# Will this change to a Trainium2 kernel pass its check?

The kernel runs 3 model parts in a row (loftr, wavlm, wan) on the 8 cores of one Trainium2 chip. It is written with Tile and Bass and kept as a source tree under src/, which a build step joins into one file. The check builds it, runs it in the instruction-level simulator with the race detector on, and compares the outputs with a reference. The source before the change passes.

## The change

~~~diff
--- a/src/common/collect.py
+++ b/src/common/collect.py
@@ -1,19 +1,22 @@
 from src.common.arena import Buf
-from src.common.kernel import BF16, P
+from src.common.kernel import BF16, CORES, P
 from src.common.matmul import chunks, transpose
 def plan(name, own, kt, first, last):
-    return [Buf(f"{name}_rowsout", (own, kt * P), BF16, first, last), Buf(f"{name}_all", (own, 8, kt * P), BF16, first, last)]
-def collect(k, name, y, bulk=True):
+    rows = Buf(f"{name}_rowsout", (own, kt * P), BF16, first, last)
+    return [rows, Buf(f"{name}_all", (own, CORES - 1, kt * P), BF16, first, last)]
+def collect(k, name, y, stream="zero"):
     kt, own = y.shape[1], y.shape[2]
-    rows, every = k.tile(f"{name}_rowsout"), k.tile(f"{name}_all")
+    rows, others = k.tile(f"{name}_rowsout"), k.tile(f"{name}_all")
     for a, n in chunks(kt, 8):
         ps = k.banks.tile([own, n * P], BF16, "rows")
         for i in range(n):
             transpose(k, ps[:, i * P : (i + 1) * P], y[:, a + i, :])
         k.nc.scalar.copy(out=rows[:, a * P : (a + n) * P], in_=ps[:])
-    k.exchange.gather(every[:], rows[:], "R p c -> S p R c", bulk)
+    k.exchange.to_zero(others[:], rows[:], stream)
 def store(k, name, out, cuts=None):
-    every = k.tile(f"{name}_all")
-    for rows, mine in cuts or [(slice(0, out.shape[0]), slice(0, every.shape[0]))]:
-        k.nc.sync.dma_start(out=out[rows, :].rearrange("(r c) f -> c r f", r=8), in_=every[mine])
+    mine, others = k.tile(f"{name}_rowsout"), k.tile(f"{name}_all")
+    for rows, own in cuts or [(slice(0, out.shape[0]), slice(0, mine.shape[0]))]:
+        dst = out[rows, :].rearrange("(r c) f -> c r f", r=CORES)
+        k.nc.sync.dma_start(out=dst[:, 0, :], in_=mine[own], cond=k.zero)
+        k.nc.sync.dma_start(out=dst[:, 1:, :], in_=others[own], cond=k.zero)
 
--- a/src/common/exchange.py
+++ b/src/common/exchange.py
@@ -1,5 +1,9 @@
 from contextlib import contextmanager
-from src.common.kernel import EVERY
+from concourse import mybir
+from concourse.libnrt import PhysicalAddress, get_dma_mask_from_physical, logical_to_physical_core_id
+from src.common.kernel import CORES, EVERY
+NODE = 128
+ARMS = 2 * NODE
 def gathering(dst, src, pattern):
     return dst, src, {"repeat": pattern}
 def scattering(dst, src, pattern):
@@ -25,8 +29,24 @@
         with self.round([t[0] for t in transfers], bulk) as r:
             for t in transfers:
                 r.send(t)
+        return r.cc.last_trigger
     def gather(self, dst, src, pattern, bulk=False):
-        self.together(gathering(dst, src, pattern), bulk=bulk)
+        return self.together(gathering(dst, src, pattern), bulk=bulk)
     def scatter(self, dst, src, pattern):
-        self.together(scattering(dst, src, pattern))
+        return self.together(scattering(dst, src, pattern))
+    def to_zero(self, dst, src, stream="zero"):
+        with self.k.tc.collective(replica_groups=EVERY, shared_outs=[dst], sems=1, stream=stream) as cc:
+            for arm in self.k.tc.SwitchCoreId([mybir.EngineType.Pool], n=ARMS):
+                rank = arm.logical % CORES
+                first = arm.logical - rank
+                there, mask = self._route(first, rank, arm.node_id_4)
+                if rank:
+                    cc.remote_dma(dst[:, rank - 1], src, remote_sem=cc.sems[0], pid=there.pnc, routing_id=there.rid, dma_engine_mask=mask)
+                else:
+                    cc.wait_entry_barrier(synchronizes=[dst])
+                    total = sum(self._route(first, r, arm.node_id_4)[1].bit_count() for r in range(1, CORES))
+                    cc.wait_inc(cc.sems[0], total, acquire=[dst])
+    def _route(self, first, rank, node):
+        here, there = (logical_to_physical_core_id(core, node) for core in (first + rank, first))
+        return PhysicalAddress.from_phys(there, node_id=node), get_dma_mask_from_physical(here, there)
 
--- a/src/common/kernel.py
+++ b/src/common/kernel.py
@@ -10,7 +10,7 @@
     def __init__(self, tc, ins, outs):
         self.tc, self.nc, self.ins, self.outs = tc, tc.nc, ins, outs
         self.pid = self.nc.sync.partition_id()
-        self.odd = self.pid % 2
+        self.odd, self.zero = self.pid % 2, self.pid == 0
         self.arena = self.banks = self.spare = self.stream = self.exchange = self.consts = None
     def tile(self, name):
         return self.arena.tile(name)
--- a/src/common/qkv.py
+++ b/src/common/qkv.py
@@ -8,16 +8,14 @@
     _, stationary, kts, t = plain(copy)
     return lambda i, a, n: h[:, a // c : (a + n) // c, i, :], stationary, kts, t
 def feature_tile(k, h, w, col, evacuate):
-    (moving, _, kts, t), first = h, None
+    moving, _, kts, t = h
     for a, n in chunks(t, 512):
         ps = k.banks.tile([P, n], F32, "qk")
         for i in range(kts):
             x = moving(i, a, n)
             out = ps[:] if len(x.shape) == 2 else ps[:].rearrange("p (r c) -> p r c", r=x.shape[1])
-            one = k.nc.tensor.matmul(out, w[:, i, col : col + P], x, start=i == 0, stop=i == kts - 1)
-            first = first or one
+            k.nc.tensor.matmul(out, w[:, i, col : col + P], x, start=i == 0, stop=i == kts - 1)
         evacuate(a, ps)
-    return first
 def values(k, h, w, col, d, bias, out):
     _, stationary, kts, t = h
     wide = d + d // 2
--- a/src/common/tokenmlp.py
+++ b/src/common/tokenmlp.py
@@ -1,17 +1,15 @@
 from src.common.fmnorm import down
 from src.common.kernel import ACT, ALU, F32, P
 def project(k, pairs_of, n_tiles, t, done):
-    per, first = 512 // t, None
+    per = 512 // t
     for a in range(0, n_tiles, per):
         m = min(per, n_tiles - a)
         ps = k.banks.tile([P, m, t], F32, "proj")
         for i in range(m):
             pairs = list(pairs_of(a + i))
             for j, (lhsT, rhs) in enumerate(pairs):
-                one = k.nc.tensor.matmul(ps[:, i, :], lhsT, rhs, start=j == 0, stop=j == len(pairs) - 1)
-                first = first or one
+                k.nc.tensor.matmul(ps[:, i, :], lhsT, rhs, start=j == 0, stop=j == len(pairs) - 1)
         done(a, ps)
-    return first
 def cols(w, kt, n):
     return w[:, kt, n * P : (n + 1) * P]
 def gelu_into(k, pre, hid, bias):
--- a/src/loftr/attention.py
+++ b/src/loftr/attention.py
@@ -38,5 +38,5 @@
     send, got = k.tile("l_send"), k.tile("l_got")
     k.nc.vector.tensor_copy(out=send[:, :, 0:HEAD], in_=ps[:, 0:512].rearrange("p (s c) -> p s c", c=HEAD))
     k.nc.vector.tensor_copy(out=send[:, :, HEAD:], in_=ps[:, 512:T].rearrange("p (s c) -> p s c", c=TAIL))
-    k.exchange.scatter(got[:], send[:], "R p S c -> S p R c")
+    return k.exchange.scatter(got[:], send[:], "R p S c -> S p R c")
 
--- a/src/loftr/plan.py
+++ b/src/loftr/plan.py
@@ -9,10 +9,10 @@
     b = [
         *(Buf(f"l_in{i}", (P, KT * P), BF16, "first", "l.norm") for i in range(TILES)),
         Buf("l_n", (P, TILES, KT * P), BF16, "l.norm", "l.norm"),
-        Buf("l_own", (OWN, KT * P), BF16, "first", "l.norm"),
+        Buf("l_own", (OWN, KT * P), BF16, "start", "l.norm"),
         Buf("l_hT", (P, KT, T), BF16, "l.norm", "l.qkv"),
         Buf("l_res", (P, KT, OWN), F32, "l.norm", "l.proj"),
-        Buf("l_wqkv", (P, KT, 2 * D + 2 * D + WIDE), BF16, "first", "l.qkv"),
+        Buf("l_wqkv", (P, KT, 2 * D + 2 * D + WIDE), BF16, "start", "l.qkv"),
         Buf("l_bv", (1, WIDE), BF16, "first", "l.qkv"),
         Buf("l_low", (P, T), F32, "l.qkv", "l.qkv"),
         Buf("l_exp", (P, T), F32, "l.qkv", "l.qkv"),
@@ -32,10 +32,10 @@
         Buf("l_pre", (P, HIDDEN // P, OWN), F32, "l.mlp", "l.mlp"),
         Buf("l_hid", (P, HIDDEN // P, OWN), BF16, "l.mlp", "l.mlp"),
         Buf("l_y", (P, KT, HEAD), BF16, "l.mlp", "w.proj"),
-        Buf("l_yall", (P, KT, OWN), BF16, "l.mlp", "w.qkv"),
+        Buf("l_yall", (P, KT, OWN), BF16, "l.mlp", "w.attn"),
     ]
     b += tokennorm.plan("l_ln", TILES, "l.norm") + attend.plan("l", TILES, D, "l.attn") + fmnorm.plan("l_ln2", KT, OWN, "l.proj")
-    b += collect.plan("l", OWN, KT, "l.mlp", "w.proj")
+    b += collect.plan("l", OWN, KT, "w.attn", "w.mlp")
     return b + vectors.plan("l", 64, "first", "l.norm", "l.mlp")
 def x_rows(i):
     return lambda k, t: [(t[:], k.ins["loftr_x"][i * P : (i + 1) * P, :])]
--- a/src/loftr/tail.py
+++ b/src/loftr/tail.py
@@ -10,9 +10,8 @@
     def done(a, ps):
         span = slice(a, a + ps.shape[1])
         k.nc.vector.tensor_tensor(out=x1[:, span, :], in0=ps[:], in1=k.tile("l_res")[:, span, :], op=ALU.add)
-    first = tokenmlp.project(k, pairs, KT, OWN, done)
+    tokenmlp.project(k, pairs, KT, OWN, done)
     fmnorm.layernorm(k, "l_ln2", x1[:], k.tile("l_h2")[:], EPS, cols["g_m"], cols["b_m"])
-    return first
 def mlp(k, cols):
     h, wup, wdn, hid = k.tile("l_h2"), k.tile("l_wup"), k.tile("l_wdn"), k.tile("l_hid")
     x1, y, every = k.tile("l_x1"), k.tile("l_y"), k.tile("l_yall")
@@ -28,7 +27,7 @@
             k.nc.vector.tensor_tensor(out=out, in0=ps[:, :, cut], in1=x1[:, span, cut], op=ALU.add)
     tokenmlp.project(k, lambda n: ((tokenmlp.cols(wdn, i, n), hid[:, i, :]) for i in range(HIDDEN // P)), KT, OWN, done)
 def hand_over(k):
-    k.exchange.gather(k.tile("w_xT")[:], k.tile("l_y")[:], "R p k c -> S p R k c")
+    return k.exchange.gather(k.tile("w_xT")[:], k.tile("l_y")[:], "R p k c -> S p R k c")
 def output(k):
     every = k.tile("l_yall")
     k.nc.gpsimd.tensor_copy(out=every[:, :, 0:HEAD], in_=k.tile("l_y")[:])
--- a/src/main.py
+++ b/src/main.py
@@ -10,7 +10,7 @@
         spec |= {f"wan_w_{c}": (None, PAIR), f"wan_b_{c}": (PAIR,)}
     for c in ("g_qn", "g_kn", "g_ckn"):
         spec[f"wan_{c}"] = (PAIR,)
-    spec |= {"wan_w_mod": (None, ALL), "wan_b_mod": (ALL,), "wan_w_up": (None, ALL), "wan_b_up": (ALL,)}
+    spec |= {"wan_w_up": (None, ALL), "wan_b_up": (ALL,)}
     spec |= {"wan_w_down": (ALL, None), "wan_mem": ("hbm", None)}
     spec["wavlm_pos_bias"] = (PAIR, None)
     return spec
--- a/src/schedule.py
+++ b/src/schedule.py
@@ -39,74 +39,84 @@
     k.stream.at("first")
     k.l_cols = cols = l_plan.columns(k)
     headsplit.value_row(k, "l_bv", k.ins["loftr_b_v"], l_plan.D)
-    k.w_cols, k.n_cols = w_plan.columns(k), n_plan.columns(k)
-    headsplit.value_row(k, "w_bv", k.ins["wavlm_b_v"], w_plan.D)
-    headsplit.value_row(k, "n_bv", k.ins["wan_b_v"], n_plan.D)
-    k.stream.small("n_bcv", [(k.tile("n_bcv")[:], k.ins["wan_b_cv"].rearrange("(o n) -> o n", o=1))])
     k.stream.at("start")
     stage(k)
     l_norm.run(k, cols.turn())
     stage(k)
     l_attention.project(k, cols)
     stage(k)
-    l_attention.run(k)
+    gate = l_attention.run(k)
     stage(k)
-    warm(k, 12)
-    k.stream.at("l.proj", l_tail.project(k, cols))
+    warm(k, 16)
+    k.stream.at("l.proj", gate)
+    k.w_cols, k.n_cols = w_plan.columns(k), n_plan.columns(k)
+    headsplit.value_row(k, "w_bv", k.ins["wavlm_b_v"], w_plan.D)
+    headsplit.value_row(k, "n_bv", k.ins["wan_b_v"], n_plan.D)
+    k.stream.small("n_bcv", [(k.tile("n_bcv")[:], k.ins["wan_b_cv"].rearrange("(o n) -> o n", o=1))])
+    l_tail.project(k, cols)
     stage(k)
     l_tail.mlp(k, cols)
-    l_tail.hand_over(k)
+    k.gate = l_tail.hand_over(k)
 def wavlm(k):
+    stage(k)
     cols = k.w_cols.turn()
     k.n_cols.turn()
-    l_tail.output(k)
     w_tail.residual(k, cols)
     n_modulation.silu(k, k.n_cols)
     stage(k)
+    warm(k, 20)
+    k.stream.at("w.qkv", k.gate)
+    w_attention.project(k, cols)
+    stage(k)
+    l_tail.output(k)
+    gate = w_attention.run(k)
+    stage(k)
+    k.stream.at("w.proj", gate)
+    n_modulation.make(k, k.n_cols, 0)
     warm(k, 12)
-    k.stream.at("w.qkv", w_attention.project(k, cols))
-    stage(k)
-    w_attention.run(k)
-    stage(k)
-    l_tail.store_output(k)
-    n_modulation.make(k, k.n_cols)
-    stage(k)
-    warm(k, 4)
-    k.stream.at("w.proj", w_tail.project(k, cols))
+    w_tail.project(k, cols)
     stage(k)
     w_tail.mlp(k, cols)
     stage(k)
-    n_modulation.derive(k, k.n_cols)
+    n_modulation.derive_first(k)
+    l_tail.store_output(k)
     n_weights.effective(k)
-    n_tail.first_norm(k)
-    stage(k)
-    n_weights.biases(k, k.n_cols)
+    k.gate = n_tail.first_norm(k)
 def wan(k):
     cols = k.n_cols
     stage(k)
-    w_tail.output(k)
+    n_weights.biases(k, cols)
+    warm(k, 16)
     stage(k)
-    k.stream.at("n.qkv", n_attention.project(k))
+    k.stream.at("n.qkv", k.gate)
+    gate = n_attention.project(k)
     n_rope.tables(k)
     stage(k)
+    k.stream.at("n.rope", gate)
     n_memory.make(k, cols)
     stage(k)
-    k.stream.at("n.rope", n_attention.normalize(k))
+    n_attention.normalize(k)
     n_memory.share(k)
     stage(k)
-    n_attention.run(k)
+    w_tail.output(k)
+    n_modulation.make(k, cols, 1)
+    gate = n_attention.run(k)
+    stage(k)
+    k.stream.at("n.proj", gate)
+    n_modulation.derive_others(k, cols)
+    n_tail.residual(k)
+    n_memory.scale(k)
+    warm(k, 16)
+    n_tail.project(k)
     stage(k)
     w_tail.store_output(k)
-    n_memory.scale(k)
-    stage(k)
-    warm(k, 8)
-    k.stream.at("n.proj", n_tail.project(k))
     n_tail.queries(k, cols)
     stage(k)
     n_cross.run(k)
     stage(k)
     n_tail.output(k, cols)
     stage(k)
+    warm(k, 8)
     n_mlp.up(k, cols)
     stage(k)
     n_mlp.down_parts(k)
--- a/src/wan/attention.py
+++ b/src/wan/attention.py
@@ -7,29 +7,27 @@
 def project(k):
     h, w = qkv.gathered(k, k.tile("n_nT"), k.tile("n_nP")), k.tile("n_weff")
     bias, gain, sums = k.tile("n_bias"), k.tile("n_gain"), k.tile("n_sums")
-    firsts = []
     for i in range(4):
         one = slice(i, i + 1)
         def evacuate(a, ps):
             k.nc.scalar.activation(out=k.tile(f"n_sq{i}")[:], in_=ps[:], func=ACT.Square, bias=bias[:, one])
             k.nc.vector.tensor_scalar(out=k.tile(f"n_raw{i}")[:], in0=ps[:], scalar1=bias[:, one], scalar2=gain[:, one], op0=ALU.add, op1=ALU.mult)
-        firsts.append(qkv.feature_tile(k, h, w, i * P, evacuate))
+        qkv.feature_tile(k, h, w, i * P, evacuate)
     for i in (0, 1):
         ps = k.banks.tile([1, T], F32, "sums")
         k.nc.tensor.matmul(ps[:], k.consts.ones[:, 0:1], k.tile(f"n_sq{2 * i}")[:], start=True, stop=False)
         k.nc.tensor.matmul(ps[:], k.consts.half, k.tile(f"n_sq{2 * i + 1}")[:], start=False, stop=True)
         k.nc.vector.tensor_copy(out=sums[:, i, :], in_=ps[:])
-    k.exchange.gather(k.tile("n_sumall")[:], sums[:], "R p i c -> S (R p) i c")
+    trigger = k.exchange.gather(k.tile("n_sumall")[:], sums[:], "R p i c -> S (R p) i c")
     qkv.values(k, h, w, 4 * D, D, k.tile("n_bveff")[:], k.tile("n_v"))
-    return firsts[0]
+    return trigger
 def normalize(k):
-    every, root, firsts = k.tile("n_sumall"), k.tile("n_root"), []
+    every, root = k.tile("n_sumall"), k.tile("n_root")
     for i in (0, 1):
         ps = k.banks.tile([P, T], F32, "root")
-        firsts.append(k.nc.tensor.matmul(ps[:], k.consts.ones8, every[:, i, :], start=True, stop=True))
+        k.nc.tensor.matmul(ps[:], k.consts.ones8, every[:, i, :], start=True, stop=True)
         inv_root(k, root[:, i, :], ps[:], F, EPS)
     rope.turn(k, root)
-    return firsts[0]
 def run(k):
     probs = (k.tile("n_p0"), k.tile("n_p1"))
     for slot in (0, 1):
@@ -47,5 +45,5 @@
     for name, cols in (("A", slice(0, D)), ("B", slice(D, WIDE))):
         send = k.tile(f"n_send{name}")
         k.nc.scalar.copy(out=send[:], in_=attend.turned(k, out, cols, "turn")[:])
-    k.exchange.together(*(scattering(k.tile(f"n_got{s}")[:], k.tile(f"n_send{s}")[:], "R p (S c) -> S p R c") for s in "AB"))
+    return k.exchange.together(*(scattering(k.tile(f"n_got{s}")[:], k.tile(f"n_send{s}")[:], "R p (S c) -> S p R c") for s in "AB"))
 
--- a/src/wan/config.py
+++ b/src/wan/config.py
@@ -3,7 +3,7 @@
 KT, HALF, TILES, WIDE = F // P, F // P // 2, T // P, D + D // 2
 EPS, SCALE = 1e-6, 0.088388348
 OWN = T // CORES
-MODS = 6 * KT // CORES
+MODS = 2 * KT // CORES, 4 * KT // CORES
 UP = HIDDEN // CORES
 UP_TILES = [(a, min(P, UP - a)) for a in range(0, UP, P)]
 GROUP = 3
--- a/src/wan/mlp.py
+++ b/src/wan/mlp.py
@@ -36,6 +36,6 @@
             k.nc.tensor.matmul(ps[:], k.consts.eye, got[:, j, r], start=r == 0, stop=r == 7)
         k.nc.vector.tensor_tensor(out=t[:, span, :], in0=ps[:], in1=down(gate[:, span], OWN), op=ALU.mult)
         k.nc.vector.tensor_tensor(out=y[:, span, :], in0=t[:, span, :], in1=x2[:, span, :], op=ALU.add)
-    collect(k, "n", y[:], bulk=False)
+    collect(k, "n", y[:])
     store(k, "n", k.outs[2])
 
--- a/src/wan/modulation.py
+++ b/src/wan/modulation.py
@@ -2,24 +2,26 @@
 from src.wan.config import GATE1, GATE2, KT, MODS, SCALE1, SCALE2, SHIFT1
 def silu(k, cols):
     k.nc.scalar.activation(out=k.tile("n_silu")[:], in_=cols["cond"], func=ACT.Silu)
-def make(k, cols):
-    w, s, own = k.tile("n_wmod"), k.tile("n_silu"), k.tile("n_modown")
-    ps = k.spare.tile([P, MODS], F32, "mod")
-    for c in range(MODS):
+def make(k, cols, group):
+    w, s, own = k.tile(f"n_wmod{group}"), k.tile("n_silu"), k.tile(f"n_modown{group}")
+    n = MODS[group]
+    ps = k.spare.tile([P, n], F32, "mod")
+    for c in range(n):
         for i in range(KT):
             k.nc.tensor.matmul(ps[:, c : c + 1], w[:, i, c * P : (c + 1) * P], s[:, i : i + 1], start=i == 0, stop=i == KT - 1)
-    k.nc.vector.tensor_tensor(out=own[:], in0=ps[:], in1=cols["b_mod"], op=ALU.add)
-    k.exchange.gather(k.tile("n_mod")[:], own[:], "R p c -> S p R c")
+    k.nc.vector.tensor_tensor(out=own[:], in0=ps[:], in1=cols[f"b_mod{group}"], op=ALU.add)
+    k.exchange.gather(k.tile(f"n_mod{group}")[:], own[:], "R p c -> S p R c", bulk=True)
 def mod(k, which):
-    return k.tile("n_mod")[:].rearrange("p r c -> p (r c)")[:, which * KT : (which + 1) * KT]
+    group, at = (0, which) if which < 2 else (1, which - 2)
+    return k.tile(f"n_mod{group}")[:].rearrange("p r c -> p (r c)")[:, at * KT : (at + 1) * KT]
 GAIN1, GAIN2, BIAS1, BIAS2 = range(4)
 def derived(k, which):
-    return k.tile("n_modx")[:, which, :]
-def derive(k, cols):
-    v = k.nc.vector
-    for which, src in ((GAIN1, SCALE1), (GAIN2, SCALE2)):
-        v.tensor_scalar(out=derived(k, which), in0=mod(k, src), scalar1=1.0, scalar2=None, op0=ALU.add)
+    return k.tile(f"n_modx{which}")[:]
+def derive_first(k):
+    k.nc.vector.tensor_scalar(out=derived(k, GAIN1), in0=mod(k, SCALE1), scalar1=1.0, scalar2=None, op0=ALU.add)
+    k.nc.vector.tensor_copy(out=k.tile("n_shift")[:], in_=mod(k, SHIFT1))
+def derive_others(k, cols):
+    k.nc.vector.tensor_scalar(out=derived(k, GAIN2), in0=mod(k, SCALE2), scalar1=1.0, scalar2=None, op0=ALU.add)
     for which, gate, bias in ((BIAS1, GATE1, "b_o"), (BIAS2, GATE2, "b_down")):
-        v.tensor_tensor(out=derived(k, which), in0=mod(k, gate), in1=cols[bias], op=ALU.mult)
-    v.tensor_copy(out=k.tile("n_shift")[:], in_=mod(k, SHIFT1))
+        k.nc.vector.tensor_tensor(out=derived(k, which), in0=mod(k, gate), in1=cols[bias], op=ALU.mult)
 
--- a/src/wan/plan.py
+++ b/src/wan/plan.py
@@ -1,3 +1,4 @@
+from concourse import bass
 from src.common import attend, collect, fmnorm, headsplit, softmax, vectors
 from src.common.arena import Buf
 from src.common.kernel import BF16, F32, P
@@ -7,16 +8,19 @@
 QKV = 4 * D + WIDE
 def early():
     return [
-        Buf("n_wmod", (P, KT, MODS * P), BF16, "l.proj", "w.proj"),
-        Buf("n_silu", (P, KT), BF16, "w.qkv", "w.proj"),
-        Buf("n_modown", (P, MODS), F32, "w.proj", "w.proj"),
-        Buf("n_mod", (P, 8, MODS), F32, "w.proj", "n.out"),
-        Buf("n_modx", (P, 4, KT), F32, "w.proj", "n.out"),
+        Buf("n_wmod0", (P, KT, MODS[0] * P), BF16, "w.qkv", "w.proj"),
+        Buf("n_wmod1", (P, KT, MODS[1] * P), BF16, "n.rope", "n.attn"),
+        Buf("n_silu", (P, KT), BF16, "w.qkv", "n.attn"),
+        Buf("n_modown0", (P, MODS[0]), F32, "w.proj", "w.mlp"),
+        Buf("n_modown1", (P, MODS[1]), F32, "n.attn", "n.proj"),
+        Buf("n_mod0", (P, 8, MODS[0]), F32, "w.proj", "n.qkv"),
+        Buf("n_mod1", (P, 8, MODS[1]), F32, "n.attn", "n.out"),
+        *(Buf(f"n_modx{i}", (P, KT), F32, "n.attn" if i else "w.proj", "n.out") for i in range(4)),
         Buf("n_shift", (P, KT), BF16, "w.proj", "n.qkv"),
         Buf("n_mem", (P, KT * P), BF16, "w.proj", "n.rope"),
         Buf("n_memT", (P, KT, P), BF16, "n.rope", "n.rope"),
         Buf("n_wck", (P, KT, GROUP * D), BF16, "w.proj", "n.rope"),
-        Buf("n_wcv", (P, KT, GROUP * D), BF16, "w.proj", "n.rope"),
+        Buf("n_wcv", (P, KT, GROUP * D), BF16, "n.qkv", "n.rope"),
         Buf("n_bcv", (1, GROUP * D), BF16, "first", "n.rope"),
         Buf("n_bv", (1, WIDE), BF16, "first", "n.qkv"),
         Buf("n_bveff", (1, WIDE), BF16, "w.mlp", "n.qkv"),
@@ -63,11 +67,11 @@
 def tail():
     pairs = HEADS // 2
     return [
-        Buf("n_woA", (D, 8, F), BF16, "n.qkv", "n.proj"),
+        Buf("n_woA", (D, 8, F), BF16, "n.rope", "n.proj"),
         Buf("n_woB", (D // 2, 8, F), BF16, "n.rope", "n.proj"),
         Buf("n_wcq", (P, KT, F), BF16, "n.rope", "n.proj"),
         Buf("n_wco", (P, KT, F), BF16, "n.proj", "n.co"),
-        Buf("n_res", (P, KT, OWN), F32, "n.qkv", "n.proj"),
+        Buf("n_res", (P, KT, OWN), F32, "n.attn", "n.proj"),
         Buf("n_x1", (P, KT, OWN), F32, "n.proj", "n.co"),
         Buf("n_x1b", (P, KT, OWN), BF16, "n.proj", "n.proj"),
         Buf("n_cqraw", (P, KT, OWN), F32, "n.proj", "n.cross"),
@@ -92,6 +96,11 @@
     ] + fmnorm.plan("n_ln1", HALF, OWN, "w.mlp") + fmnorm.plan("n_ln2", KT, OWN, "n.co") + collect.plan("n", OWN, KT, "n.out", "n.out")
 def buffers():
     return early() + attention() + tail() + vectors.plan("n", 104, "first", "w.qkv", "n.out")
+def mod_slice(k, group):
+    n = MODS[group] * P
+    return bass.ds(k.pid * n + (2 * F if group else 0), n)
+def mod_columns(k, tile, group):
+    return [(tile[:], k.ins["wan_w_mod"][:, mod_slice(k, group)].rearrange("(kt p) c -> p kt c", p=P))]
 def loads():
     def rows(name):
         return lambda k, t: [(t[:], k.ins[name].rearrange("(kt p) c -> p kt c", p=P))]
@@ -100,7 +109,7 @@
     def down_rows(k, t):
         return [(t[0:n, i, :], k.ins["wan_w_down"][a : a + n, :]) for i, (a, n) in enumerate(UP_TILES)]
     return [
-        Load("n_wmod", rows("wan_w_mod")),
+        Load("n_wmod0", lambda k, t: mod_columns(k, t, 0)),
         Load("n_wraw", lambda k, t: headsplit.weight_pieces(k, t, D, *(k.ins[f"wan_w_{c}"] for c in "qkv"))),
         Load("n_trig", trig),
         Load("n_mem", lambda k, t: [(t[:], k.ins["wan_mem"][:, :])]),
@@ -108,6 +117,7 @@
         Load("n_wcv", rows("wan_w_cv")),
         Load("n_woA", lambda k, t: headsplit.head_rows(t[:], k.ins["wan_w_o"], D)),
         Load("n_woB", lambda k, t: headsplit.half_rows(t[:], k.ins["wan_w_o"], D)),
+        Load("n_wmod1", lambda k, t: mod_columns(k, t, 1)),
         Load("n_wcq", rows("wan_w_cq")),
         Load("n_wco", rows("wan_w_co")),
         Load("n_wup", rows("wan_w_up")),
@@ -116,7 +126,8 @@
 def columns(k):
     i = k.ins
     parts = [("cond", whole(i["wan_cond"].rearrange("o f -> (o f)")))]
-    parts += [(c, whole(i[f"wan_{c}"])) for c in ("b_mod", "b_o", "b_cq", "g_cqn", "b_co", "b_down", "b_up", "b_ck", "g_ckn")]
+    parts += [(c, whole(i[f"wan_{c}"])) for c in ("b_o", "b_cq", "g_cqn", "b_co", "b_down", "b_up", "b_ck", "g_ckn")]
+    parts += [(f"b_mod{g}", [(0, MODS[g] * P, i["wan_b_mod"][mod_slice(k, g)])]) for g in (0, 1)]
     parts += [(c, headsplit.columns(k, i[f"wan_{c}"], D, "q")) for c in ("b_q", "b_k", "g_qn", "g_kn")]
     return vectors.Columns(k, "n", parts)
 
--- a/src/wan/tail.py
+++ b/src/wan/tail.py
@@ -5,9 +5,11 @@
 from src.wan.config import EPS, F, GATE1, HALF, KT, OWN, SCALE, SENDS, SHIFT2
 from src.wan.modulation import BIAS1, GAIN2, derived, mod
 def first_norm(k):
+    y = k.tile("w_y")
+    fmnorm.layernorm(k, "n_ln1", y[:], k.tile("n_n")[:], EPS, xb=y[:])
+    return k.exchange.gather(k.tile("n_nT")[:], k.tile("n_n")[:], "R p k c -> S p R k c")
+def residual(k):
     y, res = k.tile("w_y"), k.tile("n_res")
-    fmnorm.layernorm(k, "n_ln1", y[:], k.tile("n_n")[:], EPS, xb=y[:])
-    k.exchange.gather(k.tile("n_nT")[:], k.tile("n_n")[:], "R p k c -> S p R k c")
     for half in (0, 1):
         span = slice(half * HALF, (half + 1) * HALF)
         k.nc.gpsimd.tensor_tensor(out=res[:, span, :], in0=y[:], in1=down(derived(k, BIAS1)[:, span], OWN), op=ALU.add)
@@ -22,7 +24,7 @@
         k.nc.vector.tensor_tensor(out=x1[:, span, :], in0=ps[:], in1=down(gate[:, span], OWN), op=ALU.mult)
         k.nc.vector.tensor_tensor(out=x1[:, span, :], in0=x1[:, span, :], in1=res[:, span, :], op=ALU.add)
         k.nc.scalar.copy(out=k.tile("n_x1b")[:, span, :], in_=x1[:, span, :])
-    return tokenmlp.project(k, pairs, KT, OWN, done)
+    tokenmlp.project(k, pairs, KT, OWN, done)
 def queries(k, cols):
     x, w, raw, sq, r, q = (k.tile(n) for n in ("n_x1b", "n_wcq", "n_cqraw", "n_cqsq", "n_cqr", "n_cq"))
     def done(a, ps):
@@ -42,5 +44,5 @@
     tokenmlp.project(k, lambda n: [(tokenmlp.cols(w, i, n), mix[:, i, :]) for i in range(KT)], KT, OWN, done)
     fmnorm.layernorm(k, "n_ln2", x2[:], k.tile("n_h")[:], EPS, derived(k, GAIN2), mod(k, SHIFT2))
     per, every, own = KT // SENDS, k.tile("n_hT"), k.tile("n_h")
-    k.exchange.together(*(gathering(every[:, i], own[:, i * per : (i + 1) * per, :], "R p k c -> S p R k c") for i in range(SENDS)))
+    return k.exchange.together(*(gathering(every[:, i], own[:, i * per : (i + 1) * per, :], "R p k c -> S p R k c") for i in range(SENDS)))
 
--- a/src/wavlm/attention.py
+++ b/src/wavlm/attention.py
@@ -7,10 +7,9 @@
         k.nc.vector.tensor_scalar(out=k.tile("w_q")[:], in0=ps[:], scalar1=cols["b_q"], scalar2=SCALE, op0=ALU.add, op1=ALU.mult)
     def k_out(a, ps):
         k.nc.vector.tensor_scalar(out=k.tile("w_k")[:], in0=ps[:], scalar1=cols["b_k"], scalar2=None, op0=ALU.add)
-    first = qkv.feature_tile(k, h, w, 0, q_out)
+    qkv.feature_tile(k, h, w, 0, q_out)
     qkv.feature_tile(k, h, w, 2 * D, k_out)
     qkv.values(k, h, w, 4 * D, D, k.tile("w_bv")[:], k.tile("w_v"))
-    return first
 def run(k):
     q, kk, bias = k.tile("w_q"), k.tile("w_k"), k.tile("w_hankel")
     flip, probs = k.consts.flip, (k.tile("w_p0"), k.tile("w_p1"))
@@ -38,5 +37,5 @@
     ps = attend.turned(k, out, slice(0, WIDE), "turn")
     send, got = k.tile("w_send"), k.tile("w_got")
     k.nc.vector.tensor_copy(out=send[:], in_=ps[:])
-    k.exchange.scatter(got[:], send[:], "R p (S c) -> S p R c")
+    return k.exchange.scatter(got[:], send[:], "R p (S c) -> S p R c")
 
--- a/src/wavlm/plan.py
+++ b/src/wavlm/plan.py
@@ -31,11 +31,11 @@
         Buf("w_y", (P, KT, OWN), BF16, "w.mlp", "n.proj"),
     ]
     for i in range(UP_PARTS):
-        b.append(Buf(f"w_wup{i}", (P, KT, HIDDEN // UP_PARTS), BF16, "w.qkv", "w.mlp"))
+        b.append(Buf(f"w_wup{i}", (P, KT, HIDDEN // UP_PARTS), BF16, ("l.proj", "l.proj", "w.qkv")[i], "w.mlp"))
     for i in range(DOWN_PARTS):
-        b.append(Buf(f"w_wdn{i}", (P, HIDDEN // P, KT * P // DOWN_PARTS), BF16, "w.proj", "w.mlp"))
+        b.append(Buf(f"w_wdn{i}", (P, HIDDEN // P, KT * P // DOWN_PARTS), BF16, ("w.qkv", "w.proj", "w.proj")[i], "w.mlp"))
     b += attend.plan("w", TILES, D, "w.attn") + softmax.plan("w", TILES, "w.attn") + fmnorm.plan("w_ln1", KT, OWN, "w.proj")
-    b += fmnorm.plan("w_ln2", KT, OWN, "w.mlp") + collect.plan("w", OWN, KT, "n.qkv", "n.proj")
+    b += fmnorm.plan("w_ln2", KT, OWN, "w.mlp") + collect.plan("w", OWN, KT, "n.attn", "n.proj")
     return b + vectors.plan("w", 72, "first", "w.qkv", "w.mlp")
 def hankel(k, tile):
     src = k.ins["wavlm_pos_bias"]
--- a/src/wavlm/tail.py
+++ b/src/wavlm/tail.py
@@ -14,9 +14,8 @@
 def project(k, cols):
     got, wo, x1 = k.tile("w_got"), k.tile("w_wo"), k.tile("w_x1")
     pairs = lambda n: ((wo[:, r, n * P : (n + 1) * P], got[:, r, :]) for r in range(8))
-    first = tokenmlp.project(k, pairs, KT, OWN, added(k, x1, k.tile("w_res")))
+    tokenmlp.project(k, pairs, KT, OWN, added(k, x1, k.tile("w_res")))
     fmnorm.layernorm(k, "w_ln1", x1[:], k.tile("w_h")[:], EPS, cols["g_a"], cols["b_a"], wide=k.tile("w_x2")[:])
-    return first
 def mlp(k, cols):
     h, hid, x2, x3 = k.tile("w_h"), k.tile("w_hid"), k.tile("w_x2"), k.tile("w_x3")
     k.nc.vector.tensor_tensor(out=x2[:], in0=x2[:], in1=down(cols["b_down"], OWN), op=ALU.add)
~~~

## Review

The diff moves the start or end stage of several Buf entries (l_own, l_wqkv, l_yall, w_wup, w_wdn, n_wmod0) and renames some. Where do stage, Buf, Load, k.stream.at and the list of stages stand in src?

~~~text
$ grep -rnE 'Buf\(|Load\(|stream\.at|def stage|STAGES|stage\(|class |bulk|spare|to_zero' src/common
src/common/fmnorm.py:5:        Buf(f"{name}_xb", (P, kt, t), BF16, stage, stage),
src/common/fmnorm.py:6:        Buf(f"{name}_c", (P, kt, t), F32, stage, stage),
src/common/fmnorm.py:7:        Buf(f"{name}_sq", (P, kt, t), BF16, stage, stage),
src/common/fmnorm.py:8:        Buf(f"{name}_r", (P, 2, t), F32, stage, stage),
src/common/arena.py:8:class Buf:
src/common/arena.py:39:class Arena:
src/common/arena.py:52:class Banks:
src/common/stream.py:5:class Load:
src/common/stream.py:8:class Stream:
src/common/order.py:2:def stage(k):
src/common/order.py:5:    ps = k.spare.tile([P, 512], F32, "warm")
src/common/consts.py:16:    return [Buf("consts", (P, len(NAMES) * P), BF16, first, last), Buf("ones", (P, P), BF16, first, last), Buf("half", (P, 1), BF16, first, last), Buf("minus", (1, P), BF16, first, last), Buf("scalars", (P, len(SCALARS)), F32, first, last), Buf("eights", (8, 3, P), F32, first, last)]
src/common/consts.py:20:class Consts:
src/common/tokennorm.py:5:    return [Buf(f"{name}_st", (P, tiles, 2, 6), F32, stage, stage), Buf(f"{name}_mv", (P, tiles, 4), F32, stage, stage)]
src/common/vectors.py:4:    return [Buf(f"{layer}_rows", (P, P), BF16, first, used), Buf(f"{layer}_cols", (P, rows), F32, used, last)]
src/common/vectors.py:5:class Columns:
src/common/vectors.py:27:        k, ps = self.k, self.k.spare.tile([P, P], BF16, f"{self.layer}_cols")
src/common/collect.py:5:    return [Buf(f"{name}_rowsout", (own, kt * P), BF16, first, last), Buf(f"{name}_all", (own, 8, kt * P), BF16, first, last)]
src/common/collect.py:6:def collect(k, name, y, bulk=True):
src/common/collect.py:14:    k.exchange.gather(every[:], rows[:], "R p c -> S p R c", bulk)
src/common/exchange.py:7:class Round:
src/common/exchange.py:16:class Exchange:
src/common/exchange.py:20:    def round(self, dsts, bulk=False):
src/common/exchange.py:21:        stream = "bulk" if bulk else None
src/common/exchange.py:24:    def together(self, *transfers, bulk=False):
src/common/exchange.py:25:        with self.round([t[0] for t in transfers], bulk) as r:
src/common/exchange.py:28:    def gather(self, dst, src, pattern, bulk=False):
src/common/exchange.py:29:        self.together(gathering(dst, src, pattern), bulk=bulk)
src/common/attend.py:5:    return [Buf(f"{name}_mix", (P, tiles, d + d // 2), BF16, stage, stage), Buf(f"{name}_rec", (P, tiles, 2), F32, stage, stage)]
src/common/softmax.py:6:        out += [Buf(f"{name}_max{slot}", (P, tiles), F32, stage, stage), Buf(f"{name}_maxb{slot}", (P, tiles), BF16, stage, stage)]
src/common/softmax.py:7:        out += [Buf(f"{name}_top{slot}", (1, tiles * P), BF16, stage, stage)]
src/common/kernel.py:9:class Kernel:
src/common/kernel.py:14:        self.arena = self.banks = self.spare = self.stream = self.exchange = self.consts = None
~~~

The listing put Buf, Arena and Banks in src/common/arena.py lines 8, 39 and 52, and did not show the list of stages. How does Arena place a Buf by its first and last stage, and what makes two tiles with common bytes wait for each other?

~~~text
$ cat -n src/common/arena.py | sed -n '1,75p'
1	from dataclasses import dataclass
2	from concourse import bass, mybir
3	from src.common.kernel import BF16, F32
4	BANKS, BANK_BYTES = 8, 2048
5	SBUF_BYTES = 204 * 1024
6	SIZES = {F32: 4, BF16: 2, mybir.dt.int32: 4}
7	@dataclass
8	class Buf:
9	    name: str
10	    shape: tuple
11	    dtype: object
12	    born: str
13	    dies: str
14	    offset: int = -1
15	    @property
16	    def bytes(self):
17	        n = SIZES[self.dtype]
18	        for d in self.shape[1:]:
19	            n *= d
20	        return (n + 31) // 32 * 32
21	def first_fit(bufs, at):
22	    done = []
23	    for b in bufs:
24	        rivals = [d for d in done if at[d.born] <= at[b.dies] and at[b.born] <= at[d.dies]]
25	        spots = [0] + sorted(d.offset + d.bytes for d in rivals)
26	        b.offset = next(s for s in spots if all(s + b.bytes <= d.offset or d.offset + d.bytes <= s for d in rivals))
27	        done.append(b)
28	    return max(b.offset + b.bytes for b in done)
29	def place(bufs, stages):
30	    at = {s: i for i, s in enumerate(stages)}
31	    assert all(at[b.born] <= at[b.dies] for b in bufs), [b for b in bufs if at[b.born] > at[b.dies]]
32	    area = lambda b: b.bytes * (at[b.dies] - at[b.born] + 1)
33	    keys = [lambda b: -b.bytes, lambda b: -area(b), lambda b: (-(b.bytes // 8192), at[b.born]), lambda b: (-(b.bytes // 8192), -at[b.dies])]
34	    orders = [sorted(bufs, key=key) for key in keys]
35	    best = min(range(len(orders)), key=lambda i: first_fit(orders[i], at))
36	    peak = first_fit(orders[best], at)
37	    assert peak <= SBUF_BYTES, f"the plan needs {peak} bytes"
38	    return peak
39	class Arena:
40	    def __init__(self, k, bufs, stages, stack):
41	        names = [b.name for b in bufs]
42	        assert len(set(names)) == len(names), [n for n in names if names.count(n) > 1]
43	        self.peak = place(bufs, stages)
44	        self.bufs, self.tiles = {b.name: b for b in bufs}, {}
45	        self.pool = stack.enter_context(k.tc.tile_pool(name="arena", bufs=1))
46	        self.psum = stack.enter_context(k.tc.tile_pool(name="banks", bufs=1, space=bass.MemoryType.PSUM))
47	    def tile(self, name):
48	        if name not in self.tiles:
49	            b = self.bufs[name]
50	            self.tiles[name] = self.pool.tile(list(b.shape), b.dtype, name=name, tag=name, offset=b.offset)
51	        return self.tiles[name]
52	class Banks:
53	    def __init__(self, arena, banks, label):
54	        self.arena, self.banks, self.label, self.n = arena, list(banks), label, 0
55	    def tile(self, shape, dtype=F32, what="ps"):
56	        bank = self.banks[self.n % len(self.banks)]
57	        self.n += 1
58	        name = f"{self.label}_{what}_{self.n}"
59	        return self.arena.psum.tile(list(shape), dtype, name=name, tag=name, offset=bank * BANK_BYTES)
~~~

Since the same listing named Stream in src/common/stream.py line 8: when does stream.at issue the loads of a stage, on which queue, and what does its gate instruction order?

~~~text
$ cat -n src/common/stream.py | sed -n '1,60p'
1	from dataclasses import dataclass
2	from concourse import mybir
3	DEPTH = 5
4	@dataclass
5	class Load:
6	    name: str
7	    pieces: object
8	class Stream:
9	    def __init__(self, k, loads):
10	        self.k, self.loads, self.count = k, loads, 0
11	        self.ring = [k.tc.alloc_semaphore(f"stream{i}") for i in range(DEPTH)]
12	    def at(self, stage, gate=None):
13	        for load in self.loads:
14	            if self.k.arena.bufs[load.name].born == stage:
15	                self.issue(load, gate)
16	                gate = None
17	    def small(self, name, pieces):
18	        self.section(name, self.k.tile(name), pieces, self.k.tc.alloc_semaphore(name))
19	    def issue(self, load, gate=None):
20	        tile = self.k.tile(load.name)
21	        self.section(load.name, tile, list(load.pieces(self.k, tile)), self.ring[self.count % DEPTH], gate)
22	        self.count += 1
23	    def section(self, name, tile, pieces, sem, gate=None):
24	        with self.k.tc.tile_critical(name=f"load_{name}", done={(sem, 16 * len(pieces)): [tile[:]]}) as section:
25	            if gate is not None:
26	                info = mybir.DependencyInfo(mybir.DependencyClass.Sync, mybir.DependencyReason.DATA)
27	                self.k.tc.add_manual_dep(section, gate.ins.name, info, reason="queue policy")
28	            for dst, src in pieces:
29	                self.k.nc.sync.dma_start(out=dst, in_=src).then_inc(sem, 16)
~~~

The diff reorders src/schedule.py and uses the stage names l.proj, w.qkv, w.attn and n.rope. What list of stages does src/schedule.py hold, and in which order are Loads and consts set up before the layers?

~~~text
$ cat -n src/schedule.py | sed -n '1,75p'
1	from contextlib import ExitStack
2	from src.common import consts, headsplit
3	from src.common.arena import Arena, Banks
4	from src.common.exchange import Exchange
5	from src.common.kernel import Kernel
6	from src.common.order import stage, warm
7	from src.common.stream import Stream
8	from src.loftr import attention as l_attention
9	from src.loftr import norm as l_norm
10	from src.loftr import plan as l_plan
11	from src.loftr import tail as l_tail
12	from src.wan import attention as n_attention
13	from src.wan import cross as n_cross
14	from src.wan import memory as n_memory
15	from src.wan import mlp as n_mlp
16	from src.wan import modulation as n_modulation
17	from src.wan import plan as n_plan
18	from src.wan import rope as n_rope
19	from src.wan import tail as n_tail
20	from src.wan import weights as n_weights
21	from src.wavlm import attention as w_attention
22	from src.wavlm import plan as w_plan
23	from src.wavlm import tail as w_tail
24	STAGES = ["first", "start", "l.norm", "l.qkv", "l.attn", "l.proj", "l.mlp", "w.qkv", "w.attn", "w.proj", "w.mlp"]
25	STAGES += ["n.qkv", "n.rope", "n.attn", "n.proj", "n.cross", "n.co", "n.up", "n.down", "n.out"]
26	def run(tc, ins, outs):
27	    with ExitStack() as stack:
28	        k = Kernel(tc, ins, outs)
29	        bufs = consts.plan("first", "n.out") + l_plan.buffers() + w_plan.buffers() + n_plan.buffers()
30	        k.arena = Arena(k, bufs, STAGES, stack)
31	        k.banks, k.spare = Banks(k.arena, range(0, 6), "m"), Banks(k.arena, (6, 7), "s")
32	        k.stream, k.exchange = Stream(k, l_plan.loads() + w_plan.loads() + n_plan.loads()), Exchange(k)
33	        k.nc.scalar.preload_act_table_set("natural_log_exp_and_others")
34	        k.consts = consts.Consts(k)
35	        loftr(k)
36	        wavlm(k)
37	        wan(k)
38	def loftr(k):
39	    k.stream.at("first")
40	    k.l_cols = cols = l_plan.columns(k)
41	    headsplit.value_row(k, "l_bv", k.ins["loftr_b_v"], l_plan.D)
42	    k.w_cols, k.n_cols = w_plan.columns(k), n_plan.columns(k)
43	    headsplit.value_row(k, "w_bv", k.ins["wavlm_b_v"], w_plan.D)
44	    headsplit.value_row(k, "n_bv", k.ins["wan_b_v"], n_plan.D)
45	    k.stream.small("n_bcv", [(k.tile("n_bcv")[:], k.ins["wan_b_cv"].rearrange("(o n) -> o n", o=1))])
46	    k.stream.at("start")
47	    stage(k)
48	    l_norm.run(k, cols.turn())
49	    stage(k)
50	    l_attention.project(k, cols)
51	    stage(k)
52	    l_attention.run(k)
53	    stage(k)
54	    warm(k, 12)
55	    k.stream.at("l.proj", l_tail.project(k, cols))
56	    stage(k)
57	    l_tail.mlp(k, cols)
58	    l_tail.hand_over(k)
59	def wavlm(k):
60	    cols = k.w_cols.turn()
61	    k.n_cols.turn()
62	    l_tail.output(k)
63	    w_tail.residual(k, cols)
64	    n_modulation.silu(k, k.n_cols)
65	    stage(k)
66	    warm(k, 12)
67	    k.stream.at("w.qkv", w_attention.project(k, cols))
68	    stage(k)
69	    w_attention.run(k)
70	    stage(k)
71	    l_tail.store_output(k)
72	    n_modulation.make(k, k.n_cols)
73	    stage(k)
74	    warm(k, 4)
75	    k.stream.at("w.proj", w_tail.project(k, cols))
~~~

Stream.issue (stream.py lines 19-22) gives each Load the ring semaphore count % 5, section (lines 23-29) puts its DMAs on nc.sync, and first_fit shares bytes only by declared stages. The diff makes gates from cc.last_trigger. How does the present Exchange round send and wait?

~~~text
$ cat -n src/common/exchange.py | sed -n '1,34p'
1	from contextlib import contextmanager
2	from src.common.kernel import EVERY
3	def gathering(dst, src, pattern):
4	    return dst, src, {"repeat": pattern}
5	def scattering(dst, src, pattern):
6	    return dst, src, {"rearrange": pattern}
7	class Round:
8	    def __init__(self, cc):
9	        self.cc, self.n = cc, 0
10	    def send(self, transfer):
11	        dst, src, pattern = transfer
12	        sem = self.cc.sems[self.n]
13	        self.n += 1
14	        inc = self.cc.remote_dma_broadcast_einops(dst, src, remote_sem=sem, **pattern)
15	        self.cc.wait_inc(sem, inc, acquire=[dst])
16	class Exchange:
17	    def __init__(self, k):
18	        self.k = k
19	    @contextmanager
20	    def round(self, dsts, bulk=False):
21	        stream = "bulk" if bulk else None
22	        with self.k.tc.collective(replica_groups=EVERY, shared_outs=list(dsts), sems=len(dsts), stream=stream) as cc:
23	            yield Round(cc)
24	    def together(self, *transfers, bulk=False):
25	        with self.round([t[0] for t in transfers], bulk) as r:
26	            for t in transfers:
27	                r.send(t)
28	    def gather(self, dst, src, pattern, bulk=False):
29	        self.together(gathering(dst, src, pattern), bulk=bulk)
30	    def scatter(self, dst, src, pattern):
31	        self.together(scattering(dst, src, pattern))
~~~

The diff also moves the births of l_own and l_wqkv and the death of l_yall. Which other loftr buffers and loads lie in these stages, and is each load requested by a stream.at call that exists?

~~~text
$ cat -n src/loftr/plan.py | sed -n '1,75p'
1	from src.common import attend, collect, fmnorm, headsplit, tokennorm, vectors
2	from src.common.arena import Buf
3	from src.common.kernel import BF16, F32, P
4	from src.common.stream import Load
5	from src.common.vectors import whole
6	from src.loftr.norm import own_rows
7	from src.loftr.config import D, HEAD, HIDDEN, KT, OWN, T, TILES, WIDE
8	def buffers():
9	    b = [
10	        *(Buf(f"l_in{i}", (P, KT * P), BF16, "first", "l.norm") for i in range(TILES)),
11	        Buf("l_n", (P, TILES, KT * P), BF16, "l.norm", "l.norm"),
12	        Buf("l_own", (OWN, KT * P), BF16, "first", "l.norm"),
13	        Buf("l_hT", (P, KT, T), BF16, "l.norm", "l.qkv"),
14	        Buf("l_res", (P, KT, OWN), F32, "l.norm", "l.proj"),
15	        Buf("l_wqkv", (P, KT, 2 * D + 2 * D + WIDE), BF16, "first", "l.qkv"),
16	        Buf("l_bv", (1, WIDE), BF16, "first", "l.qkv"),
17	        Buf("l_low", (P, T), F32, "l.qkv", "l.qkv"),
18	        Buf("l_exp", (P, T), F32, "l.qkv", "l.qkv"),
19	        Buf("l_bq1", (P, 2), F32, "l.qkv", "l.qkv"),
20	        Buf("l_q", (P, T), BF16, "l.qkv", "l.attn"),
21	        Buf("l_k", (P, T), BF16, "l.qkv", "l.attn"),
22	        Buf("l_v", (P, TILES, WIDE + 2), BF16, "l.qkv", "l.attn"),
23	        Buf("l_p0", (P, TILES, T), BF16, "l.attn", "l.attn"),
24	        Buf("l_p1", (P, TILES, T), BF16, "l.attn", "l.attn"),
25	        Buf("l_send", (WIDE, 8, OWN), BF16, "l.attn", "l.attn"),
26	        Buf("l_got", (WIDE, 8, OWN), BF16, "l.attn", "l.proj"),
27	        Buf("l_wo", (WIDE, 8, KT * P), BF16, "start", "l.proj"),
28	        Buf("l_x1", (P, KT, OWN), F32, "l.proj", "l.mlp"),
29	        Buf("l_h2", (P, KT, OWN), BF16, "l.proj", "l.mlp"),
30	        Buf("l_wup", (P, KT, HIDDEN), BF16, "start", "l.mlp"),
31	        Buf("l_wdn", (P, HIDDEN // P, KT * P), BF16, "start", "l.mlp"),
32	        Buf("l_pre", (P, HIDDEN // P, OWN), F32, "l.mlp", "l.mlp"),
33	        Buf("l_hid", (P, HIDDEN // P, OWN), BF16, "l.mlp", "l.mlp"),
34	        Buf("l_y", (P, KT, HEAD), BF16, "l.mlp", "w.proj"),
35	        Buf("l_yall", (P, KT, OWN), BF16, "l.mlp", "w.qkv"),
36	    ]
37	    b += tokennorm.plan("l_ln", TILES, "l.norm") + attend.plan("l", TILES, D, "l.attn") + fmnorm.plan("l_ln2", KT, OWN, "l.proj")
38	    b += collect.plan("l", OWN, KT, "l.mlp", "w.proj")
39	    return b + vectors.plan("l", 64, "first", "l.norm", "l.mlp")
40	def x_rows(i):
41	    return lambda k, t: [(t[:], k.ins["loftr_x"][i * P : (i + 1) * P, :])]
42	def loads():
43	    def rows(name):
44	        return lambda k, t: [(t[:], k.ins[name].rearrange("(kt p) c -> p kt c", p=P))]
45	    return [
46	        *(Load(f"l_in{i}", x_rows(i)) for i in range(TILES)),
47	        Load("l_wqkv", lambda k, t: headsplit.weight_pieces(k, t, D, *(k.ins[f"loftr_w_{c}"] for c in "qkv"))),
48	        Load("l_own", own_rows),
49	        Load("l_wo", lambda k, t: headsplit.head_rows(t[0:D], k.ins["loftr_w_o"], D) + headsplit.half_rows(t[D:WIDE], k.ins["loftr_w_o"], D)),
50	        Load("l_wup", rows("loftr_w_mup")),
51	        Load("l_wdn", rows("loftr_w_mdown")),
52	    ]
53	def columns(k):
54	    i = k.ins
55	    parts = [(c, whole(i[f"loftr_{c}"])) for c in ("g_a", "b_a", "b_o", "g_m", "b_m", "b_mup", "b_mdown")]
56	    parts += [(c, headsplit.columns(k, i[f"loftr_{c}"], D, "q")) for c in ("b_q", "b_k")]
57	    return vectors.Columns(k, "l", parts)
~~~

The diff moves the births of w_wup0 and w_wup1 to l.proj and that of w_wdn0 to w.qkv. Which stages do the other wavlm buffers span, and in which order do the wavlm loads stand?

~~~text
$ cat -n src/wavlm/plan.py | sed -n '1,75p'
1	from concourse import bass
2	from src.common import attend, collect, fmnorm, headsplit, softmax, vectors
3	from src.common.arena import Buf
4	from src.common.kernel import BF16, F32, P
5	from src.common.stream import Load
6	from src.common.vectors import whole
7	from src.wavlm.config import BIAS_MID, BLOCK, D, HIDDEN, KT, OWN, T, TILES, WIDE
8	UP_PARTS, DOWN_PARTS = 3, 3
9	def buffers():
10	    b = [
11	        Buf("w_xT", (P, 8, KT, OWN), BF16, "l.mlp", "w.qkv"),
12	        Buf("w_xP", (P, KT, T), BF16, "w.qkv", "w.qkv"),
13	        Buf("w_wqkv", (P, KT, 4 * D + WIDE), BF16, "l.proj", "w.qkv"),
14	        Buf("w_bv", (1, WIDE), BF16, "first", "w.qkv"),
15	        Buf("w_hankel", (P, 2, 3 * P), BF16, "l.proj", "w.attn"),
16	        Buf("w_q", (P, T), BF16, "w.qkv", "w.attn"),
17	        Buf("w_k", (P, T), BF16, "w.qkv", "w.attn"),
18	        Buf("w_v", (P, TILES, WIDE + 2), BF16, "w.qkv", "w.attn"),
19	        Buf("w_p0", (P, TILES, BLOCK), BF16, "w.attn", "w.attn"),
20	        Buf("w_p1", (P, TILES, BLOCK), BF16, "w.attn", "w.attn"),
21	        Buf("w_send", (WIDE, T), BF16, "w.attn", "w.attn"),
22	        Buf("w_got", (WIDE, 8, OWN), BF16, "w.attn", "w.proj"),
23	        Buf("w_wo", (WIDE, 8, KT * P), BF16, "l.proj", "w.proj"),
24	        Buf("w_res", (P, KT, OWN), F32, "w.qkv", "w.proj"),
25	        Buf("w_x1", (P, KT, OWN), F32, "w.proj", "w.proj"),
26	        Buf("w_x2", (P, KT, OWN), F32, "w.proj", "w.mlp"),
27	        Buf("w_h", (P, KT, OWN), BF16, "w.proj", "w.mlp"),
28	        Buf("w_pre", (P, HIDDEN // P, OWN), F32, "w.mlp", "w.mlp"),
29	        Buf("w_hid", (P, HIDDEN // P, OWN), BF16, "w.mlp", "w.mlp"),
30	        Buf("w_x3", (P, KT, OWN), F32, "w.mlp", "w.mlp"),
31	        Buf("w_y", (P, KT, OWN), BF16, "w.mlp", "n.proj"),
32	    ]
33	    for i in range(UP_PARTS):
34	        b.append(Buf(f"w_wup{i}", (P, KT, HIDDEN // UP_PARTS), BF16, "w.qkv", "w.mlp"))
35	    for i in range(DOWN_PARTS):
36	        b.append(Buf(f"w_wdn{i}", (P, HIDDEN // P, KT * P // DOWN_PARTS), BF16, "w.proj", "w.mlp"))
37	    b += attend.plan("w", TILES, D, "w.attn") + softmax.plan("w", TILES, "w.attn") + fmnorm.plan("w_ln1", KT, OWN, "w.proj")
38	    b += fmnorm.plan("w_ln2", KT, OWN, "w.mlp") + collect.plan("w", OWN, KT, "n.qkv", "n.proj")
39	    return b + vectors.plan("w", 72, "first", "w.qkv", "w.mlp")
40	def hankel(k, tile):
41	    src = k.ins["wavlm_pos_bias"]
42	    first = BIAS_MID - (2 * P - 1)
43	    out = []
44	    for slot, head in ((0, k.odd * 2), (1, 1)):
45	        row = src[bass.ds(head, 1), first : first + 1]
46	        out.append((tile[:, slot, :], bass.AP(row.tensor, row.offset, [[1, P], [1, 3 * P]])))
47	    return out
48	def block(name, i, parts):
49	    def pieces(k, tile):
50	        src = k.ins[name].rearrange("(kt p) c -> p kt c", p=P)
51	        n = src.shape[2] // parts
52	        return [(tile[:], src[:, :, i * n : (i + 1) * n])]
53	    return pieces
54	def loads():
55	    out = [
56	        Load("w_wqkv", lambda k, t: headsplit.weight_pieces(k, t, D, *(k.ins[f"wavlm_w_{c}"] for c in "qkv"))),
57	        Load("w_hankel", hankel),
58	        Load("w_wo", lambda k, t: headsplit.head_rows(t[0:D], k.ins["wavlm_w_o"], D) + headsplit.half_rows(t[D:WIDE], k.ins["wavlm_w_o"], D)),
59	    ]
60	    out += [Load(f"w_wup{i}", block("wavlm_w_up", i, UP_PARTS)) for i in range(UP_PARTS)]
61	    return out + [Load(f"w_wdn{i}", block("wavlm_w_down", i, DOWN_PARTS)) for i in range(DOWN_PARTS)]
62	def columns(k):
63	    i = k.ins
64	    parts = [(c, whole(i[f"wavlm_{c}"])) for c in ("b_o", "g_a", "b_a", "b_up", "b_down", "g_m", "b_m")]
65	    parts += [(c, headsplit.columns(k, i[f"wavlm_{c}"], D, "q")) for c in ("b_q", "b_k")]
66	    return vectors.Columns(k, "w", parts)
~~~

The diff's to_zero uses tc.collective, SwitchCoreId, remote_dma, wait_entry_barrier and wait_inc, and together returns last_trigger. Where are these defined in lib, and what do they promise on barriers and streams?

~~~text
$ grep -rnE 'def (collective|SwitchCoreId|remote_dma|wait_entry_barrier|wait_inc|last_trigger|tile_critical|add_manual_dep|get_dma_mask_from_physical|logical_to_physical_core_id|from_phys|node_id_4|trigger)|last_trigger|node_id_4' lib/concourse
(library or docs, not printed)
~~~

The lib grep pointed to integration.py line 7088 for collective, bass.py line 2179 for the arm's id and tile_rust.pyi line 849 for tile_critical, and it did not show wait_entry_barrier. Which lines define the entry barrier, remote_dma and stream semantics that to_zero in the diff relies on?

~~~text
$ grep -rnE 'wait_entry_barrier|def remote_dma\(|entry barrier|own_entry|last_trigger' docs
(library or docs, not printed)
~~~

The docs grep pointed to collectives.md line 380, which names the entry barrier of tc.collective among the handshakes that a remote DMA into a peer may be ordered after, if the replica group holds that peer, and gives no rule for streams. Which library lines implement the barrier wait, remote_dma of the collective and the check of overlapping streams?

~~~text
$ grep -rnE 'def wait_entry_barrier|wait_entry_barrier\(|def last_trigger|_last_trigger|\.last_trigger|synchronizes|def collective\(|def SwitchCoreId|entry.barrier.*(stream|sender|trigger)' lib/concourse/tile.py
(library or docs, not printed)
~~~

The grep pointed to lib/concourse/tile.py line 877, which passes synchronizes, to lines 1008 and 1105 for the two last_trigger assignments and to line 1200 for wait_entry_barrier. Does the tile library's remote_dma make the sender wait for the barrier, or only the arm that calls wait_entry_barrier, and does it record a source read?

~~~text
$ cat -n lib/concourse/tile.py | sed -n '1140,1219p'
(library or docs, not printed)
~~~

Lines 1200-1209 of lib/concourse/tile.py say that a transfer carries the barrier wait itself, and that wait_entry_barrier serves a core that, in the basic block at hand, starts with something other than a transfer; the source read was not shown there. The diff adds n_wmod1 at n.rope and moves stream.at n.rope ahead of the memory step. Which WAN buffers and loads share those stages, and how large are they?

~~~text
$ cat -n src/wan/plan.py | sed -n '12,91p'
12	        Buf("n_modown", (P, MODS), F32, "w.proj", "w.proj"),
13	        Buf("n_mod", (P, 8, MODS), F32, "w.proj", "n.out"),
14	        Buf("n_modx", (P, 4, KT), F32, "w.proj", "n.out"),
15	        Buf("n_shift", (P, KT), BF16, "w.proj", "n.qkv"),
16	        Buf("n_mem", (P, KT * P), BF16, "w.proj", "n.rope"),
17	        Buf("n_memT", (P, KT, P), BF16, "n.rope", "n.rope"),
18	        Buf("n_wck", (P, KT, GROUP * D), BF16, "w.proj", "n.rope"),
19	        Buf("n_wcv", (P, KT, GROUP * D), BF16, "w.proj", "n.rope"),
20	        Buf("n_bcv", (1, GROUP * D), BF16, "first", "n.rope"),
21	        Buf("n_bv", (1, WIDE), BF16, "first", "n.qkv"),
22	        Buf("n_bveff", (1, WIDE), BF16, "w.mlp", "n.qkv"),
23	        Buf("n_ckraw", (P, GROUP, P), F32, "n.rope", "n.rope"),
24	        Buf("n_cksq", (P, GROUP, P), BF16, "n.rope", "n.rope"),
25	        Buf("n_ckown", (P, GROUP, P), BF16, "n.rope", "n.attn"),
26	        Buf("n_cvown", (P, GROUP * D), BF16, "n.rope", "n.attn"),
27	        Buf("n_cksum", (1, P), F32, "n.rope", "n.attn"),
28	        Buf("n_ckall", (8, P), F32, "n.rope", "n.proj"),
29	        Buf("n_ckr", (P, 2, P), F32, "n.proj", "n.proj"),
30	        Buf("n_ck", (P, 8, GROUP, P), BF16, "n.rope", "n.cross"),
31	        Buf("n_cv", (P, 8, GROUP * D), BF16, "n.rope", "n.cross"),
32	        Buf("n_trig", (P, 2, TILES, D // 2), BF16, "w.proj", "n.qkv"),
33	        Buf("n_trig2", (P, 2, TILES, D // 2, 2), BF16, "n.qkv", "n.qkv"),
34	        Buf("n_cos", (P, T), BF16, "n.qkv", "n.rope"),
35	        Buf("n_sin", (P, T), BF16, "n.qkv", "n.rope"),
36	        Buf("n_wraw", (P, KT, QKV), BF16, "w.proj", "n.qkv"),
37	        Buf("n_wtmp", (P, QKV), F32, "w.mlp", "n.qkv"),
38	        Buf("n_weff", (P, HALF, QKV), BF16, "w.mlp", "n.qkv"),
39	        Buf("n_bias", (P, 4), F32, "w.mlp", "n.qkv"),
40	        Buf("n_gain", (P, 4), F32, "w.mlp", "n.qkv"),
41	    ]
42	def attention():
43	    b = [
44	        Buf("n_n", (P, HALF, OWN), BF16, "w.mlp", "n.qkv"),
45	        Buf("n_nT", (P, 8, HALF, OWN), BF16, "w.mlp", "n.qkv"),
46	        Buf("n_nP", (P, HALF, T), BF16, "n.qkv", "n.qkv"),
47	        Buf("n_v", (P, TILES, WIDE + 2), BF16, "n.qkv", "n.attn"),
48	        Buf("n_sums", (1, 2, T), F32, "n.qkv", "n.rope"),
49	        Buf("n_sumall", (8, 2, T), F32, "n.qkv", "n.rope"),
50	        Buf("n_root", (P, 2, T), F32, "n.rope", "n.rope"),
51	        Buf("n_sendA", (D, T), BF16, "n.attn", "n.proj"),
52	        Buf("n_sendB", (D // 2, T), BF16, "n.attn", "n.proj"),
53	        Buf("n_gotA", (D, 8, OWN), BF16, "n.attn", "n.proj"),
54	        Buf("n_gotB", (D // 2, 8, OWN), BF16, "n.attn", "n.proj"),
55	        Buf("n_p0", (P, TILES, T), BF16, "n.attn", "n.attn"),
56	        Buf("n_p1", (P, TILES, T), BF16, "n.attn", "n.attn"),
57	    ]
58	    for i in range(4):
59	        b += [Buf(f"n_sq{i}", (P, T), BF16, "n.qkv", "n.qkv"), Buf(f"n_raw{i}", (P, T), BF16, "n.qkv", "n.rope")]
60	        b += [Buf(f"n_c{i}", (P, T), BF16, "n.rope", "n.rope"), Buf(f"n_s{i}", (P, T), BF16, "n.rope", "n.rope")]
61	        b += [Buf(f"n_qk{i}", (P, T), BF16, "n.rope", "n.attn")]
62	    return b + attend.plan("n", TILES, D, "n.attn") + softmax.plan("n", TILES, "n.attn")
63	def tail():
64	    pairs = HEADS // 2
65	    return [
66	        Buf("n_woA", (D, 8, F), BF16, "n.qkv", "n.proj"),
67	        Buf("n_woB", (D // 2, 8, F), BF16, "n.rope", "n.proj"),
68	        Buf("n_wcq", (P, KT, F), BF16, "n.rope", "n.proj"),
69	        Buf("n_wco", (P, KT, F), BF16, "n.proj", "n.co"),
70	        Buf("n_res", (P, KT, OWN), F32, "n.qkv", "n.proj"),
71	        Buf("n_x1", (P, KT, OWN), F32, "n.proj", "n.co"),
72	        Buf("n_x1b", (P, KT, OWN), BF16, "n.proj", "n.proj"),
73	        Buf("n_cqraw", (P, KT, OWN), F32, "n.proj", "n.cross"),
74	        Buf("n_cqsq", (P, KT, OWN), BF16, "n.proj", "n.cross"),
75	        Buf("n_cqr", (P, OWN), F32, "n.proj", "n.cross"),
76	        Buf("n_cq", (P, KT, OWN), BF16, "n.proj", "n.cross"),
77	        Buf("n_cmax", (P, pairs), F32, "n.cross", "n.cross"),
78	        Buf("n_csum", (P, pairs), F32, "n.cross", "n.cross"),
79	        Buf("n_cp", (P, pairs, MEM), BF16, "n.cross", "n.cross"),
80	        Buf("n_cpT", (P, pairs, 2, P), BF16, "n.cross", "n.cross"),
81	        Buf("n_cmix", (P, KT, OWN), BF16, "n.cross", "n.co"),
82	        Buf("n_x2", (P, KT, OWN), F32, "n.co", "n.out"),
83	        Buf("n_h", (P, KT, OWN), BF16, "n.co", "n.up"),
84	        Buf("n_hT", (P, SENDS, 8, KT // SENDS, OWN), BF16, "n.co", "n.up"),
85	        Buf("n_wup", (P, KT, UP), BF16, "n.proj", "n.up"),
86	        Buf("n_wdn", (P, len(UP_TILES), F), BF16, "n.proj", "n.down"),
87	        Buf("n_hid", (P, len(UP_TILES), T), BF16, "n.up", "n.down"),
88	        Buf("n_part", (P, SENDS, 8, KT // SENDS, OWN), BF16, "n.down", "n.out"),
89	        Buf("n_parts", (P, SENDS, 8, KT // SENDS, OWN), BF16, "n.down", "n.out"),
90	        Buf("n_y", (P, KT, OWN), BF16, "n.out", "n.out"),
91	        Buf("n_ysum", (P, KT, OWN), F32, "n.out", "n.out"),
~~~

The plan lines show that the buffers whose last stage is n.qkv have died by the new point of stream.at n.rope, and the diff shows that n.rope gains n_wmod1; their numeric dimensions were not printed, so capacity stays open. Does the check confirm that neither memory nor the to_zero semaphores fail?

## Verdict

1. The change delays some births and advances those of w_wup0, w_wup1 and w_wdn0, splits n_wmod, moves stream.at calls before the work of their stages, gates them on exchange triggers, and replaces the l, w and n output gathers with to_zero. 2. Bytes: arena.py lines 21-28 keep tiles apart when their stage ranges meet. In the diff, l_tail.output runs in w.attn, where l_yall dies and l_rowsout is born, and its store runs in w.mlp. w_tail.output runs in n.attn and its store in n.proj. These match the new ranges. 3. stream.at n.rope follows n_attention.project and rope.tables. n_wraw, n_weff, n_nP and n_trig (wan/plan.py lines 32-46) die in n.qkv; n_wck, n_mem and n_raw survive into n.rope. No conflict was found in these ranges. 4. Capacity: n_wmod0 is a third of old n_wmod; n.rope gains n_wmod1. Dimensions were not printed, so the 204 KiB limit (arena.py line 5) is open, likely met. 5. to_zero: lib/concourse/tile.py lines 1200-1209 say a transfer carries the barrier wait; core 0 waits explicitly. The increment total, source tracking and stream reuse of semaphores were not read: open, likely sound. 6. Ring semaphores (stream.py lines 19-29) keep depth 5; the reuse rule of tile_critical and cond were not read: open. 7. The gates come from earlier exchanges, so a cycle is unlikely. The weightiest open risks are capacity and the to_zero count; both likely hold.

Forecast: passes.

## The check

~~~text
tile_stack_loftr_wavlm_wan.py: 37 modules, 1398 lines
Relative error of output 0 in the simulator: 2.915e-03
Relative error of output 1 in the simulator: 8.245e-03
Relative error of output 2 in the simulator: 7.909e-03
1 passed
~~~

## What the pass rests on

The check passed with relative errors up to 8.245e-03, so neither capacity nor the semaphores failed. The count in to_zero was left open. The earlier grep pointed to lib/concourse/tile.py line 877, which passes synchronizes: what does the wait around it do with its total, and which accesses does acquire hold back?

~~~text
$ cat -n lib/concourse/tile.py | sed -n '818,890p'
(library or docs, not printed)
~~~

Lines 868-878 of lib/concourse/tile.py concern a kept semaphore only, so they did not answer what the wait on a block's own semaphore does. How does wait_inc itself treat the total and acquire?

~~~text
$ cat -n lib/concourse/tile.py | sed -n '745,823p'
(library or docs, not printed)
~~~

Lines 756-759 and 797-806 of lib/concourse/tile.py show, for a semaphore slot that is not a kept one and on which the arms announce different totals, that what depends on the wait within one arm is held to that arm's own total, and what depends on it after the join is held to the largest of the arms' totals. In to_zero, core 0's arm is the one that announces a total. What does the check say when that total leaves out rank 1?

The total in to_zero makes core 0's store of the other cores' rows wait for the increments of all seven senders. Without rank 1's share the semaphore reaches the awaited value while one sender's increments are still missing, and any six senders' worth can meet it. The DMA that reads others in store is then not ordered behind the last arrival, and the race detector should report that the wait can be met by different increments, or that the store reads rows still being written.

~~~diff
--- a/src/common/exchange.py
+++ b/src/common/exchange.py
@@ -44,7 +44,7 @@
                     cc.remote_dma(dst[:, rank - 1], src, remote_sem=cc.sems[0], pid=there.pnc, routing_id=there.rid, dma_engine_mask=mask)
                 else:
                     cc.wait_entry_barrier(synchronizes=[dst])
-                    total = sum(self._route(first, r, arm.node_id_4)[1].bit_count() for r in range(1, CORES))
+                    total = sum(self._route(first, r, arm.node_id_4)[1].bit_count() for r in range(2, CORES))
                     cc.wait_inc(cc.sems[0], total, acquire=[dst])
     def _route(self, first, rank, node):
         here, there = (logical_to_physical_core_id(core, node) for core in (first + rank, first))
~~~

The build succeeds, and the run fails in the race detector on core 0 (worker 1) with SemaphoreRace on the to_zero semaphore, since the wait is below the total that arrives.

~~~text
tile_stack_loftr_wavlm_wan.py: 37 modules, 1398 lines
E   concourse.bass_interp.WorkerRaceCondition: Worker process crashed during simulation: 1 (exit code 1)
E   Worker 1 raised bass_rust.SemaphoreRace: SP (I-10513) waits for semaphore $115 collective_2_88 >= 64, which can be met by core 6 (I-953) (incremented it to 8), core 2 (I-960) (incremented it to 24), core 7 (I-954) (incremented it to 32), core 3 (I-961) (incremented it to 48), core 5 (I-956) (incremented it to 56), core 4 (I-955) (incremented it to 64) and also by core 2 (I-960) (incremented it to 24), core 7 (I-954) (incremented it to 32), core 3 (I-961) (incremented it to 48), core 5 (I-956) (incremented it to 56), core 4 (I-955) (incremented it to 64), core 1 (I-959) (incremented it to 80): on hardware the wait may pass after either.
1 failed
~~~

## Why

In src/common/exchange.py, to_zero has ranks 1 to 7 send their rows into core 0's tile, and core 0 announces a total summed over those seven ranks, with acquire=[dst]; store in src/common/collect.py reads that tile later. The changed kernel passed with that total. With range(2, CORES) in its place, worker 1, core 0, raised SemaphoreRace: SP waited for $115 collective_2_88 >= 64, which could be met by cores 6, 2, 7, 3, 5 and 4, and also with core 1 in place of core 6. This bears out the total alone; the runs do not isolate the moved births and deaths of buffers, the stream gates or the entry barrier. In these runs, waits for the increments of all the senders held, and a wait that left one sender's share out could be met by different sets of senders and failed.

Read before the verdict: src/common/arena.py:1-75, src/common/stream.py:1-60, src/schedule.py:1-75, src/common/exchange.py:1-34, src/loftr/plan.py:1-75, src/wavlm/plan.py:1-75, lib/concourse/tile.py:1140-1219, src/wan/plan.py:12-91.
